# Will this change to a Trainium2 kernel pass its check?

The kernel runs 3 model parts in a row (gemma, jetmoe, whisper) on the 8 cores of one Trainium2 chip. It is written with Tile and Bass and kept as a source tree under src/, which a build step joins into one file. The check builds it, runs it in the instruction-level simulator with the race detector on, and compares the outputs with a reference. The source before the change passes.

## The change

~~~diff
--- a/src/common/exchange.py
+++ b/src/common/exchange.py
@@ -73,15 +73,16 @@
         every = [piece for parity in range(2) for _, pieces in moves(parity) for piece in pieces]
         self._sent(lane, 16, [src for _, src in every])
         self.cc.wait_inc(arrived, 16, acquire=[dst for dst, _ in every])
-    def to_root(self, parts):
+    def to_root(self, parts, everyone=False):
         arrivals = [self._begin(False)[0] for _ in parts]
         for core in arms(self.tc, [POOL]):
             for arrived, (slot, src, landing) in zip(arrivals, parts):
-                if core.rank:
+                if core.rank or everyone:
                     how = dict(dma_engine_mask=core.engines_to(0), **core.target(0))
                     self.cc.remote_dma(slot(core.rank), src, remote_sem=arrived, local_sem=None, **how)
-                else:
-                    self.cc.wait_inc(arrived, increments_to_root(), acquire=landing)
+            for arrived, (slot, src, landing) in zip(arrivals, parts):
+                if not core.rank:
+                    self.cc.wait_inc(arrived, increments_to_root(everyone), acquire=landing)
         self._sent()
     def _settle_oldest(self):
         lane = self.unread[0][0]
--- a/src/common/ring.py
+++ b/src/common/ring.py
@@ -10,9 +10,9 @@
         self.fed, self.freed, self.issued = sems.ring("fed", n), sems.get("freed"), sems.get("issued")
         self.n, self.pieces, self.slots = n, list(pieces), {}
         self.used = {}
-    def feed(self, name, numbers):
+    def feed(self, name, numbers, after=None):
         sync = self.nc.sync
-        with section(self.tc, name) as done:
+        with section(self.tc, name, after) as done:
             done(self.issued, 1, *(self.slots[slot] for slot in sorted({i % self.n for i in numbers})))
             sync.sem_inc(self.issued, 1)
             for i in numbers:
--- a/src/common/topology.py
+++ b/src/common/topology.py
@@ -24,11 +24,11 @@
     for arm in tc.SwitchCoreId(engines, n=ARMS):
         yield Core(arm)
 @cache
-def increments_to_root():
+def increments_to_root(everyone):
     sums = {}
     for i in range(ARMS):
         core = Core(ArmIdentity(i, n=ARMS))
-        if core.rank:
+        if core.rank or everyone:
             chip = (core.arm.node_id_4, core.arm.logical // N_CORES)
             sums[chip] = sums.get(chip, 0) + core.engines_to(0).bit_count()
     (total,) = set(sums.values())
--- a/src/gemma/down.py
+++ b/src/gemma/down.py
@@ -24,7 +24,7 @@
     k.ex_out.scatter_blocks(k.got[t][:], part[:])
 def finish(k, t):
     nc, r, got, pair = k.nc, k.r[t], k.got[t], k.pair
-    combine(nc, got[:, 0:4, :], got[:, 0:4, :], got[:, 4:8, :], ALU.add)
+    k.arrived = combine(nc, got[:, 0:4, :], got[:, 0:4, :], got[:, 4:8, :], ALU.add)
     combine(nc, pair[:], got[:, 0:2, :], got[:, 2:4, :], ALU.add)
     combine(nc, k.y2[:], pair[:, 0, :], pair[:, 1, :], ALU.add)
     nc.vector.tensor_tensor_reduce(
--- a/src/jetmoe/body.py
+++ b/src/jetmoe/body.py
@@ -36,21 +36,23 @@
         "squares:0 transpose:0 gather:0 take:0",
         "squares:1 transpose:1 gather:1 take:1 norms:0:2 preload:silu products:0",
         "activate:0 products:1 activate:1",
-        "squares:2 transpose:2 gather:2 take:2 norms:2:3 products:2 activate:2",
+        "squares:2 transpose:2 gather:2 take:2 norms:2:3 turn:0 turn:1 products:2 activate:2 turn:2",
     )
     play(k, order[step], STAGES)
+    if step == TB - 1:
+        k.hidden = shared_gather_send(k, slice(0, step * P))
 def last_tile(k):
     take_tile(k, TB - 1)
     play(k, f"norms:{TB - 1}:{TB} prepare_scales scales gathered:{ND - 1}:{ND}", STAGES)
+def connect_hidden(k):
+    k.hidden_tiles()
+    k.ex_hidden = open_exchange(k, [k.hs_all], 4, 0, "b", patient=False)
 def connect(k, following):
     k.received_tiles(following)
-    remote = [k.hs_all, k.s_recv, *k.y_recv, k.following]
+    remote = [k.s_recv, *k.y_recv, k.following]
     k.ex = open_exchange(k, remote, SENDS, 7, "a", patient=False)
 def shared_expert(k):
-    order = f"""
-        products:3 turn:0 gathered:0:4 turn:1 load_slots gathered:4:8 turn:2 gathered:8:{BLOCKS_BEFORE}
-    """
-    play(k, order, STAGES)
+    play(k, f"products:3 gathered:0:4 load_slots gathered:4:{BLOCKS_BEFORE}", STAGES)
 def gate_section(k, p):
     nc = k.nc
     with section(k.tc, "gate") as done:
@@ -100,11 +102,11 @@
 def routed_expert(k):
     p = k.p
     gate_section(k, p)
-    hidden = shared_gather_send(k)
+    k.hidden += shared_gather_send(k, slice((TB - 1) * P, TB * P))
     load_window_starts(k)
     up_start_section(k, p)
-    for arrival in hidden:
-        k.ex.arrive(arrival)
+    for arrival in k.hidden:
+        k.ex_hidden.arrive(arrival)
     up_section(k, p)
     k.free("hs_all")
 def overflow_check(k):
--- a/src/jetmoe/combine.py
+++ b/src/jetmoe/combine.py
@@ -24,21 +24,22 @@
         pairs = [(k.weigh[:, u, :], k.y_recv[i][:, u, cols]) for u in range(2)]
         accumulate(k.nc, ob, pairs, start=False, skip_group_check=True)
     for cols, ob, which in sum_places(k, g):
-        take(k.nc, which, k.near[i][0:OWN, 0, cols], ob)
+        take(k.nc, which, k.own[i][:, cols], ob)
 def collect(k):
-    def part(i, near, far):
+    def part(i, own, near, far):
         def slot(rank):
             if rank < IN_SBUF[i]:
                 return near[ts(rank % 2, OWN), rank // 2, :]
             return far[ts(rank - IN_SBUF[i], OWN), :]
-        return slot, near[0:OWN, 0, :], [near[:]] + ([far[:, :]] if far is not None else [])
+        return slot, own[:], [near[:]] + ([far[:, :]] if far is not None else [])
     look_back(k.nc, k.following, on=POOL)
-    k.ex_root.to_root([part(i, *both) for i, both in enumerate(zip(k.near, k.far))])
+    k.ex_root.to_root([part(i, *three) for i, three in enumerate(zip(k.own, k.near, k.far))], everyone=True)
+    k.free("own")
 def hand_on(k, i):
     cols, width = batch_columns(i), k.following.shape[1]
     if cols.start < width:
         n = min(cols.stop, width) - cols.start
-        hand_over(k.ex, k.following, k.near[i][0:OWN:TB, 0, 0:n], slice(cols.start, cols.start + n))
+        hand_over(k.ex, k.following, k.own[i][0:OWN:TB, 0:n], slice(cols.start, cols.start + n))
 def store(k):
     for core in arms(k.tc, [SP]):
         for i, (near, far) in enumerate(zip(k.near, k.far)) if core.rank == 0 else ():
--- a/src/jetmoe/config.py
+++ b/src/jetmoe/config.py
@@ -32,7 +32,7 @@
 SEND_BEHIND = 2 * N_PIECES + COMPLETE[0] + 1
 FSJ = FSL // 16
 DSL = D // N_CORES
-SENDS = 3 + len(BATCHES) + 2
+SENDS = 1 + len(BATCHES) + 2
 def batch_columns(i):
     first, (last, n) = GROUPS[BATCHES[i][0]][0], GROUPS[BATCHES[i][-1]]
     return slice(first * P, (last + n) * P)
--- a/src/jetmoe/layer.py
+++ b/src/jetmoe/layer.py
@@ -25,21 +25,22 @@
         self.squares = []
         self.sg_s = self.small("sg_s", [P, FSL], F32)
         self.hs = [self.tile(region, f"hs{b}", [P, FSL]) for b, region in enumerate(("small", "small", "more"))]
+    def hidden_tiles(self):
+        self.hsT, self.hs_all = self.tile("hsT", "hsT", [P, 2, T]), self.tile("hs_all", "hs_all", [P, FSJ, T])
     def received_tiles(self, following):
         self.free("gates")
         self.following = self.tile("next", "next_x", following)
         tile = self.tile
-        self.hs_all = tile("hs_all", "hs_all", [P, FSJ, T])
         self.s_recv = tile("s_recv", "s_recv", [OWN, D])
         self.y_recv = [tile("y_recv", f"y_recv{i}", [P, 2, batch_width(i)]) for i in range(len(BATCHES))]
-        self.hsT = tile("hsT", "hsT", [P, 2, T])
         self.hs_last = tile("last", "hs_last", [P, FSL])
         self.sg_last = tile("last", "sg_last", [P, FSL], F32)
         self.s_send = tile("s_send", "s_send", [P, TB, DSL])
     def finished_tiles(self):
-        self.near, self.far = [], []
+        self.own, self.near, self.far = [], [], []
         for i, in_sbuf in enumerate(IN_SBUF):
             n, rows = batch_width(i), T - in_sbuf * OWN
+            self.own.append(self.tile("own", f"own{i}", [OWN, n]))
             self.near.append(self.tile("near", f"near{i}", [P, in_sbuf // 2, n]))
             self.far.append(self.nc.dram_tensor(f"far{i}", [rows, n], BF16) if rows else None)
         self.finished = [*self.near, *(far[:, :] for far in self.far if far is not None)]
--- a/src/jetmoe/overflow.py
+++ b/src/jetmoe/overflow.py
@@ -115,8 +115,8 @@
 def replace_rows(k, total):
     for here, there in owned(k, total):
         k.nc.sync.dma_start(out=here, in_=there)
-    for i, near in enumerate(k.near):
-        k.nc.vector.tensor_copy(near[0:OWN, 0, :], k.dense_own[:, batch_columns(i)])
+    for i, own in enumerate(k.own):
+        k.nc.vector.tensor_copy(own[:], k.dense_own[:, batch_columns(i)])
     x = k.tile("dense", "dense_next", k.following.shape, F32)
     k.nc.sync.dma_start(out=x[:], in_=total[0 : x.shape[0], 0 : x.shape[1]])
     k.nc.vector.tensor_copy(k.following[:], x[:])
--- a/src/jetmoe/plan.py
+++ b/src/jetmoe/plan.py
@@ -15,6 +15,7 @@
     s_recv=area("H2", 0, 4096),
     y_recv=area("A B", 0, 8192),
     near=area("E", 0, 8704),
+    own=area("H2", 19520, 4096),
     sg=area("H2", 4736, 14784),
     hid=area("D1", 0, 7392),
     yw=area("D1", 7392, 8192),
--- a/src/jetmoe/shared.py
+++ b/src/jetmoe/shared.py
@@ -38,14 +38,14 @@
     copy = take(nc, ACT, k.hsT[0:FSB, 1, ts(b, P)], tb[0:FSB, P : 2 * P])
     if p is not None:
         copy.then_inc(p.tile3, 1)
-def shared_gather_send(k):
+def shared_gather_send(k, tokens):
     nj = P // 16
     return [
-        k.ex.everyone(
-            k.hs_all[:, js, :], src, "R (j i) f -> S (R i) j f", sizes={"j": js.stop - js.start}, tracked=False,
+        k.ex_hidden.everyone(
+            k.hs_all[:, js, tokens], src, "R (j i) f -> S (R i) j f", sizes={"j": js.stop - js.start}, tracked=False,
             later=True,
         )
-        for src, js in ((k.hsT[:, 0, :], slice(0, nj)), (k.hsT[0:FSB, 1, :], slice(nj, FSJ)))
+        for src, js in ((k.hsT[:, 0, tokens], slice(0, nj)), (k.hsT[0:FSB, 1, tokens], slice(nj, FSJ)))
     ]
 def shared_down_place(k):
     return k.bank[N_BANKS - 1][:, 512 - DSL : 512]
--- a/src/schedule.py
+++ b/src/schedule.py
@@ -30,9 +30,8 @@
         gemma_body.output(gemma, beside_output(gemma, moe, routing))
         jetmoe_body.last_tile(moe)
         store_rows(gemma, NT - 1)
-        feed(moe, (3, 11))
         gemma.ex_out.settle()
-        gemma.free("late", "rows", "sums", "pair", "got", "parts", "x1_own")
+        gemma.free("late", "rows", "sums", "pair", "parts", "x1_own")
         jetmoe_body.connect(moe, [P, TEXT_WIDTH])
         jetmoe_body.shared_expert(moe)
         moe.free("ws")
@@ -48,9 +47,9 @@
         moe.map.let_go()
         moe.free(*(region for region in moe.map.regions if region not in ("near", "next")))
         whisper_body.token_path(text, lambda: collect(moe), lambda: store_moe(moe))
-def feed(moe, slots, pieces=None):
+def feed(moe, slots, pieces=None, after=None):
     moe.slots(*slots)
-    moe.ring.feed(f"ring{slots[0]}", pieces or slots)
+    moe.ring.feed(f"ring{slots[0]}", pieces or slots, after)
 def beside_units(moe, routing):
     def between(n):
         if n == NT:
@@ -77,6 +76,10 @@
             moe.x_own = gemma.own
             moe.input_tiles()
             gemma.spare = spare_columns(moe)
+        elif t == NT + 1:
+            gemma.free("got")
+            feed(moe, (3, 11), after=gemma.arrived)
+            jetmoe_body.connect_hidden(moe)
         elif t == NT + 2:
             store_rows(gemma, 2)
         if t >= NT - 1:
--- a/src/whisper/loads.py
+++ b/src/whisper/loads.py
@@ -33,7 +33,6 @@
     k.w_cv = [tile("w_cv", f"w_cv{n}", [P, 5, 320]) for n in range(2)]
     k.mem += [tile("memT", "mem3", [P, D])] + [tile("frames_last", f"mem{f}", [P, D]) for f in (4, 5)]
     k.w_oO = tile("frames_last", "w_oO", [P, N_CORES, CW])
-    k.w_cq = tile("w_cq", "w_cq", [P, NK, CW])
     memr = tiles_of(ins["mem"][:, :])
     wck, wcv = runs(ins["w_ck"][:, :]), runs(ins["w_cv"][:, :])
     wo = ins["w_o"][:, :].rearrange("(i r) c -> r i c", r=320)
@@ -47,11 +46,13 @@
     w_o += [load(k.w_oC, mid, k.w_oC[:].rearrange("p q c -> p (q c)"))]
     k.stream.section("ld_whisper", [mem(0), *halves(k.w_ck, wck), mem(1), *qkv])
     k.next_loads = [*w_o, mem(2), mem(3)]
-    k.middle_loads = [[mem(4), load(k.w_cq, runs(ins["w_cq"][:, :])), mem(5)], halves(k.w_cv, wcv)]
+    k.middle_loads = [[mem(4), mem(5)], halves(k.w_cv, wcv)]
 def next_loads(k):
     k.stream.section("ld_whisper2", k.next_loads, after=k.mark["x"], in_flight=lambda i: IN_FLIGHT)
 def late_weights(k):
     ins = k.ins
+    k.w_cq = k.tile("w_cq", "w_cq", [P, NK, CW])
+    k.middle_loads[0].insert(1, load(k.w_cq, runs(ins["w_cq"][:, :])))
     k.w_coO = k.tile("w_out", "w_coO", [P, N_CORES, CW])
     k.w_coC = k.tile("w_out", "w_coC", [64, 4, CW])
     wco = ins["w_co"][:, :].rearrange("(i r) c -> r i c", r=320)
~~~

## Review

Nothing has been read yet. The change moves the hidden-state gather into its own exchange, adds an own region in H2, and moves a ring feed earlier. Which files does src/ hold?

~~~text
$ wc -l src/*
     1 src/NAME
   206 src/build.py
    77 src/common/arena.py
    36 src/common/constants.py
   113 src/common/exchange.py
    24 src/common/hw.py
    52 src/common/norms.py
    34 src/common/order.py
    54 src/common/products.py
    28 src/common/program.py
    72 src/common/ring.py
    27 src/common/softmax.py
    41 src/common/stream.py
    47 src/common/sync.py
    47 src/common/topology.py
    48 src/common/vectors.py
    32 src/gemma/attention.py
    99 src/gemma/body.py
    29 src/gemma/config.py
    54 src/gemma/down.py
   104 src/gemma/layer.py
    52 src/gemma/loads.py
    47 src/gemma/mlp.py
    58 src/gemma/oproj.py
    32 src/gemma/plan.py
    82 src/gemma/qkv.py
   131 src/jetmoe/body.py
    49 src/jetmoe/combine.py
    52 src/jetmoe/config.py
    57 src/jetmoe/dispatch.py
    57 src/jetmoe/down.py
    55 src/jetmoe/layer.py
    31 src/jetmoe/loads.py
   122 src/jetmoe/overflow.py
    41 src/jetmoe/plan.py
   139 src/jetmoe/route.py
    64 src/jetmoe/routed.py
    71 src/jetmoe/shared.py
    11 src/main.py
    84 src/schedule.py
   131 src/whisper/body.py
    72 src/whisper/columns.py
    25 src/whisper/config.py
    76 src/whisper/cross_attn.py
    95 src/whisper/cross_kv.py
    48 src/whisper/cross_q.py
    31 src/whisper/layer.py
    65 src/whisper/loads.py
   109 src/whisper/mlp.py
    26 src/whisper/plan.py
    94 src/whisper/self_attn.py
    74 src/whisper/vectors.py
  3306 total
~~~

The listing answered the question: src/ holds 3306 lines in all, in the folders gemma, jetmoe, whisper and common and in four files at the top. Which byte ranges do the regions of src/jetmoe/plan.py occupy?

~~~text
$ cat -n src/jetmoe/plan.py | sed -n '1,41p'
1	from src.common.arena import SLOT, area
2	from src.common.hw import ACT, DVE
3	REGIONS = dict(
4	    gates=area("A", 4416, 160),
5	    small=area("H1", 0, 2 * SLOT),
6	    ws=area("D2", 4608, 11264),
7	    hT=area("D0", 4768 + SLOT, 5376),
8	    last=area("C", 2 * SLOT, 1056),
9	    more=area("H2", 4096, 640),
10	    xT=area("D1", 0, 16384),
11	    hsT=area("D1", 16384, 2048),
12	    s_send=area("D2", 2 * SLOT, 2048),
13	    hs_all=area("F", 0, 11264),
14	    next=area("F", 11264, 2560),
15	    s_recv=area("H2", 0, 4096),
16	    y_recv=area("A B", 0, 8192),
17	    near=area("E", 0, 8704),
18	    sg=area("H2", 4736, 14784),
19	    hid=area("D1", 0, 7392),
20	    yw=area("D1", 7392, 8192),
21	    y_send=area("F G", 13920, 8192),
22	    slot0=area("H1", 2 * SLOT, SLOT),
23	    slot1=area("C", 0, SLOT),
24	    slot2=area("C", SLOT, SLOT),
25	    slot3=area("D0", 4768, SLOT),
26	    slot4=area("D3", 0, SLOT),
27	    slot5=area("D3", SLOT, SLOT),
28	    slot6=area("H0", 0, SLOT),
29	    slot7=area("H0", SLOT, SLOT),
30	    slot8=area("H0", 2 * SLOT, SLOT),
31	    slot9=area("D2", 0, SLOT),
32	    slot10=area("D2", SLOT, SLOT),
33	    slot11=area("E", 0, SLOT),
34	    dense=area("C"),
35	    dense_w=area("H1", 2 * SLOT, SLOT),
36	)
37	BANKS = dict(route=6, weigh=7)
38	DOWN_BANKS = ((0, 3), (3, 3), (6, 3), (9, 3), (12, 2), (14, 2))
39	CUT_BANKS = ({DVE: 0, ACT: 1}, {DVE: 2, ACT: 3}, {DVE: 4}, {ACT: 5})
40	TURN_BANKS = ((6, 7), (6, 7), (0, 1), (4, 5))
41	SUM_BANKS = ({DVE: 2, ACT: 3}, {DVE: 6, ACT: 7}, {DVE: 0}, {ACT: 1})
~~~

The plan puts hs_all at F 0. Which gemma regions, got above others, share bytes with slot3, slot11, hsT and hs_all?

~~~text
$ cat -n src/gemma/plan.py | sed -n '1,32p'
1	from src.common.arena import SLOT, area
2	REGIONS = dict(
3	    late=area("A", 0, 4416),
4	    rows=area("B"),
5	    mid=area("C"),
6	    x=area("D0"),
7	    xT=area("D1"),
8	    w_in=area("D2"),
9	    mix=area("D3"),
10	    wo=area("E"),
11	    h2=area("F"),
12	    wr=area("G"),
13	    w0=area("H0"),
14	    w1=area("H1"),
15	    w2=area("H2"),
16	    w_down=area("D0 D1 D2", 0, 41472),
17	    x1_own=area("D2", 15872, 2304),
18	    hid=area("E"),
19	    sums=area("C", 2 * SLOT, 1152),
20	    pair=area("H2", 0, 2304),
21	    got=area("F"),
22	    parts=area("G"),
23	    own=area("D0", 0, 4608),
24	    next=area("H2", 4736, 18432),
25	)
26	BANKS = dict(
27	    xT=(0, 1, 6), rot=7, k=2, v=3, q=(4, 5), scores=6, pT=1, mix=7,
28	    gain_a=3, row=(5, 1, 1, 1), y=(2, 3), sum_y=0, x1T=0, r2=6,
29	    gate=(4, 2), up=(5, 3),
30	    gate_pipe=(0, 2, 4), up_pipe=(1, 3, 5),
31	    y2=(0, 1, 2, 3, 4, 5), sum_y2=7,
32	)
~~~

got, hid and w_down share bytes with hs_all, slot11 and hsT: the gemma plan puts w_down over D0, D1 and part of D2, which covers slot3 and hsT; hid shares E with slot11. Where are w_down and hid freed relative to the callback between(NT + 1)?

~~~text
$ cat -n src/gemma/body.py | sed -n '40,99p'
40	    load_tables(k)
41	    k.program.rank(ACT)
42	    k.c.make_zeros()
43	    keep_warm(k, 9, 7)
44	    k.c.make_identity()
45	    make_mask(k)
46	    k.ga = one_plus(k, "mid", "ga", k.ga_raw[:], [P, KD])
47	    k.c.make_identity32()
48	    play(k, "x:0 stats:0 warm:4:4 xx:1 stats:1 scale:0", STAGES)
49	def attention(k):
50	    k.steps = steps = tokens(k, q=project_q, a=attend, o=output_projection)
51	    for u in range(2):
52	        steps |= {f"k{u}": project_k(k, u), f"v{u}": project_v(k, u), f"rot{u}": rotary_tables(k, u)}
53	    order = """
54	        k0* v0* xx:2 xx:3 stats:2 stats:3 rot0 k1* rot0* rotate:0 scale:1 v1* rot1
55	        q0* rot1* q1 a0 q1* a0 q2 a1 a0* rotate:1 q2* a1 q3 q3 gains a1* a2 q3* o0 a2 a3 o0* a2*
56	    """
57	    play(k, order, STAGES, steps)
58	def projection_and_norm(k):
59	    order = """
60	        share:0:y a3 o1 a3* o1* load_up share:1:y warm:4:6 residual:0 o2 input:0 share:0:x o2* residual:1 o3 share:2:y
61	        input:1 share:1:x o3*
62	    """
63	    play(k, order, STAGES, k.steps)
64	def first_units(k):
65	    k.hidden_tiles()
66	    steps = tokens(k, s=mlp_scale) | {f"u{t}": gate_up(k, 0, t, t) for t in range(NT)}
67	    order = """
68	        u0 share:3:y residual:2 u0 input:2 share:2:x residual:3 u0 s0 input:3 share:3:x load_second u1 s0* u0* u1 s1 u1
69	        s1* u1* u2 u2 u2 s2
70	    """
71	    play(k, order, STAGES, steps)
72	    load_gate_up(k, 2, None)
73	    load_down(k)
74	    load_owned_gain(k)
75	    play(k, "u3 s2* u2* u3 s3 u3 s3* u3*", STAGES, steps)
76	    k.ex.settle()
77	    k.free("w0", "mix")
78	def other_units(k, between):
79	    for n in range(NT, 3 * NT):
80	        g, t = divmod(n, NT)
81	        gate_up_pipeline(k, g, t, n)
82	        if n == 2 * NT - 1:
83	            k.free("w1")
84	        between(n)
85	def output(k, between):
86	    k.output_tiles()
87	    make_gain(k)
88	    k.ex_out = open_exchange(k, [k.x1_own, *k.got, *k.next], 2 * NT + 1, 4, "c")
89	    send_x1(k)
90	    ends = [finish(k, t) for t in range(NT)]
91	    for t in range(NT):
92	        down(k, t, {1: ends[t - 2 : t - 1], 2: ends[t - 1 : t]} if t else {})
93	        between(t)
94	    run(ends[NT - 2])
95	    between(NT)
96	    run(ends[NT - 1], 1)
97	    between(NT + 1)
98	    run(ends[NT - 1])
99	    between(NT + 2)
~~~

gemma/body.py calls between(NT + 1) after one step of the last finish, and between(NT + 2) at the end. The changed play calls sit in src/jetmoe/body.py. Which step index does each output turn carry?

~~~text
$ cat -n src/jetmoe/body.py | sed -n '1,80p'
1	from src.common.exchange import open_exchange
2	from src.common.hw import ACT, AF, DVE, N_BANKS, N_CORES, P
3	from src.common.order import play
4	from src.common.ring import Reader
5	from src.common.sync import section
6	from src.jetmoe.combine import finish_sums, hand_on, send_rows, start_sums
7	from src.jetmoe.config import (
8	    BATCHES, BLOCKS_BEFORE, COMPLETE, DOWN, E, ND, N_GROUPS, N_PIECES, SEND_BEHIND, SENDS, TB,
9	)
10	from src.jetmoe.dispatch import (
11	    evacuate_gathered, evacuate_tile, gather_tile, norm_scales, slot_scales, slot_scales_prepare, sum_squares,
12	    transpose_tile,
13	)
14	from src.jetmoe.down import copy_rows, cut_windows, down_pieces, turn_windows
15	from src.jetmoe.overflow import recompute_dense
16	from src.jetmoe.route import load_slots_in_use, load_window_starts
17	from src.jetmoe.routed import (
18	    Projection, activate_gate, gate_projection, multiply_up, up_projection_rest, up_projection_start,
19	)
20	from src.jetmoe.shared import (
21	    shared_activate, shared_gather_send, shared_products, shared_rows_exchange, shared_turn, take_shared_rows,
22	)
23	def preload(k, function):
24	    k.nc.scalar.preload_act_table(dict(silu=AF.Silu)[function])
25	def gathered_blocks(k, first, end):
26	    evacuate_gathered(k, range(first, end))
27	STAGES = dict(
28	    preload=preload, squares=sum_squares, transpose=transpose_tile, gather=gather_tile, take=evacuate_tile,
29	    norms=norm_scales, prepare_scales=slot_scales_prepare, scales=slot_scales, gathered=gathered_blocks,
30	    products=shared_products, activate=shared_activate, turn=shared_turn, load_slots=load_slots_in_use,
31	)
32	def take_tile(k, b):
33	    play(k, f"squares:{b} transpose:{b} gather:{b} take:{b}{':1' * (b == TB - 1)}", STAGES)
34	def early_tiles(k, step):
35	    order = (
36	        "squares:0 transpose:0 gather:0 take:0",
37	        "squares:1 transpose:1 gather:1 take:1 norms:0:2 preload:silu products:0",
38	        "activate:0 products:1 activate:1",
39	        "squares:2 transpose:2 gather:2 take:2 norms:2:3 products:2 activate:2",
40	    )
41	    play(k, order[step], STAGES)
42	def last_tile(k):
43	    take_tile(k, TB - 1)
44	    play(k, f"norms:{TB - 1}:{TB} prepare_scales scales gathered:{ND - 1}:{ND}", STAGES)
45	def connect(k, following):
46	    k.received_tiles(following)
47	    remote = [k.hs_all, k.s_recv, *k.y_recv, k.following]
48	    k.ex = open_exchange(k, remote, SENDS, 7, "a", patient=False)
49	def shared_expert(k):
50	    order = f"""
51	        products:3 turn:0 gathered:0:4 turn:1 load_slots gathered:4:8 turn:2 gathered:8:{BLOCKS_BEFORE}
52	    """
53	    play(k, order, STAGES)
54	def gate_section(k, p):
55	    nc = k.nc
56	    with section(k.tc, "gate") as done:
57	        k.shape_reg = nc.tensor.shape_register(0)
58	        nc.tensor.move_shape([k.shape_reg], [[(1, k.n_slots)]])
59	        shared_activate(k, TB - 1, p)
60	        evacuate_gathered(k, range(BLOCKS_BEFORE, ND - 1), signal=p.blocks)
61	        gate_projection(k, p)
62	        activate_gate(k, p)
63	        used = [k.hsT, k.hs_last, k.sg_last, k.rstd, k.c.ident, k.sg, k.hT, k.gT, k.slot_rstd, *k.bank]
64	        done(p.tile3, 4, *used, *k.ring.read())
65	def up_start_section(k, p):
66	    with section(k.tc, "up_start") as done:
67	        p.up = Projection(k, p, 1)
68	        up_projection_start(k, p)
69	        done(p.started, 1, k.hT, *k.bank, *k.ring.read())
70	def up_section(k, p):
71	    with section(k.tc, "up") as done:
72	        up_projection_rest(k, p)
73	        take_shared_rows(k, p)
74	        multiply_up(k, p)
75	        done(p.sent, TB, k.s_send, k.hs_all, k.wsd)
76	        done(p.summed, TB, k.hid, k.c.zeros, *k.bank, *k.ring.read())
77	        done(p.upped, N_BANKS, k.sg, k.hT)
78	def down_section(k, p):
79	    with section(k.tc, "down") as done:
80	        for i, groups in enumerate(BATCHES):
~~~

early_tiles step 3 now turns three blocks and sends. got is freed at between(NT + 1): which steps of finish in gemma/down.py still read got after that?

~~~text
$ cat -n src/gemma/down.py | sed -n '1,54p'
1	from src.common.exchange import hand_over_blocks
2	from src.common.hw import ACT, ALU, DVE, P, SP, ts
3	from src.common.norms import power
4	from src.common.order import run
5	from src.common.products import accumulate, combine, product, scaled_sum, take
6	from src.common.topology import arms
7	from src.common.vectors import one_plus
8	from src.gemma.config import CHUNKS, COLS, D, EPS, FC, NT, OWN
9	TAKES = (DVE, ACT, DVE, ACT, ACT)
10	def send_x1(k):
11	    k.ex_out.scatter_rows(k.x1_own[:], k.x1[:])
12	def make_gain(k):
13	    k.g_m2 = one_plus(k, "late", "g_m2", k.g_m2_raw[:], [P, COLS])
14	def down(k, t, beside):
15	    part = k.parts[t % 2]
16	    if t >= 2:
17	        k.ex_out.release(part)
18	    for c, (lo, hi) in enumerate(CHUNKS):
19	        y = k.psum("y2", [P, hi - lo], turn=len(CHUNKS) * t + c)
20	        accumulate(k.nc, y[:], [(k.hid[t, n // 3][:, n % 3, :], k.w_down[n][:, lo:hi]) for n in range(FC // P)])
21	        take(k.nc, TAKES[c], part[:, lo:hi], y[:])
22	        for end in beside.get(c, ()):
23	            run(end, 1)
24	    k.ex_out.scatter_blocks(k.got[t][:], part[:])
25	def finish(k, t):
26	    nc, r, got, pair = k.nc, k.r[t], k.got[t], k.pair
27	    combine(nc, got[:, 0:4, :], got[:, 0:4, :], got[:, 4:8, :], ALU.add)
28	    combine(nc, pair[:], got[:, 0:2, :], got[:, 2:4, :], ALU.add)
29	    combine(nc, k.y2[:], pair[:, 0, :], pair[:, 1, :], ALU.add)
30	    nc.vector.tensor_tensor_reduce(
31	        out=k.rows_out[t][:], in0=k.y2[:], in1=k.y2[:], scale=1.0 / D, scalar=0.0, op0=ALU.mult, op1=ALU.add,
32	        accum_out=r[:, 8:9],
33	    )
34	    combine(nc, k.y2[:], k.y2[:], k.g_m2[:], ALU.mult)
35	    yield
36	    if k.spare is None:
37	        ps, how = k.psum("sum_y2", [P, 1])[:], {}
38	    else:
39	        ps, how = k.spare[:, t : t + 1], dict(start=False, skip_group_check=True)
40	    product(nc, ps, k.same[:].rearrange("p c i -> p (c i)"), r[:, 8:9], **how)
41	    nc.vector.tensor_scalar_add(r[:, 4:5], ps, EPS)
42	    power(nc, r[:, 5:6], r[:, 4:5], k.c.minus_half[:])
43	    scaled_sum(nc, k.rows_out[t][:], k.y2[:], r[:, 5:6], k.x1_own[:, t, :])
44	    hand_over_blocks(k.ex_out, k.next[t][:], k.rows_out[t][:])
45	    k.stream.store((k.own_rows[ts(t, P), :], k.rows_out[t][:]))
46	def store(k, t):
47	    for core in arms(k.tc, [SP]):
48	        if core.rank == 0:
49	            k.stream.store((k.out[ts(t, P), :], k.next[t][:]))
50	def keep_own(k):
51	    k.nc.vector.memset(k.own[:], 0.0)
52	    for t in range(NT):
53	        rows = k.own[32 * t : 32 * t + OWN, :].rearrange("i (c f) -> i c f", f=COLS)
54	        k.stream.store((rows, k.own_rows[ts(t, P), :].rearrange("(c i) f -> i c f", i=OWN)))
~~~

finish reads got in the lines above its first yield, before between(NT + 1). In what order does src/gemma/layer.py free hid and w_down and place own, next and got?

~~~text
$ cat -n src/gemma/layer.py | sed -n '48,104p'
48	        self.v = [tile("w1", f"v{u}", [P, 2, 2, P]) for u in range(2)]
49	        self.tmp_k = [tile("w1", f"tmp_k{i}", [P, 2, 256]) for i in range(2)]
50	        self.tmp_q = [tile("w1", f"tmp_q{i}", [P, 2, P]) for i in range(2)]
51	        self.q_raw = [tile("w1", f"q_raw{i}", [P, 2, P]) for i in range(2)]
52	        self.qT = [tile("w2", f"qT{t}", [P, 2, P]) for t in range(NT)]
53	        self.mix = [tile("w2", f"mix{t}", [P, 2, P]) for t in range(NT)]
54	        self.att = [
55	            {
56	                "th": tile("w2", f"th{i}", [P, 384], F32),
57	                "p": tile("w2", f"p{i}", [P, 384]),
58	                "pT": tile("w2", f"pT{i}", [P, 3, P]),
59	                "st": tile("mid", f"st{i}", [P, 8], F32),
60	            }
61	            for i in range(2)
62	        ]
63	        self.yg = [tile("w2", f"yg{t}", [P, COLS], F32) for t in range(NT)]
64	        self.junk = tile("late", "junk", [P, COLS])
65	        self.junk_x = tile("w2", "junk_x", [P, D])
66	        for name in ("sx", "sx_eps", "ra"):
67	            setattr(self, name, tile("mid", name, [P, NT], F32))
68	    def mlp_tiles(self):
69	        tile = self.tile
70	        self.row, self.rows = tile("mid", "row", [P, P], F32), tile("mid", "rows", [P, P], F32)
71	        self.shares = [tile("mid", f"shares{t}", [P, N_CORES, 1], F32) for t in range(NT)]
72	        self.added = [tile("mid", f"added{t}", [P, N_CORES + 1], F32) for t in range(NT)]
73	        self.r = [tile("late", f"r{t}", [P, 9], F32) for t in range(NT)]
74	        self.x1 = tile("late", "x1", [P, NT, COLS])
75	        self.x1T = [(tile("mid", f"x1T{t}", [P, 2, P]), tile("mid", f"x1r{t}", [16, 2, P])) for t in range(NT)]
76	        self.r2 = tile("mid", "r2", [P, NT, P], F32)
77	        self.diag = tile("mid", "diag", [P, 2, P])
78	        gate = tile("mid", "gate", [P, 3, P], F32)
79	        self.gu = [
80	            {"gate": gate, "gelu": tile("mid", f"gelu{i}", [P, 3, P]), "up": tile("mid", f"up{i}", [P, 3, P])}
81	            for i in range(2)
82	        ]
83	    def hidden_tiles(self):
84	        self.free("wo")
85	        self.hid = {(t, g): self.tile("hid", f"hid{t}{g}", [P, 3, P]) for t in range(NT) for g in range(NG)}
86	    def output_tiles(self):
87	        self.free("h2", "w2", "wr", "mid")
88	        tile = self.tile
89	        self.x1_own = tile("x1_own", "x1_own", [P, NT, COLS])
90	        self.got = [tile("got", f"got{t}", [P, N_CORES, COLS]) for t in range(NT)]
91	        self.parts = [tile("parts", f"part{i}", [P, D]) for i in range(2)]
92	        self.y2, self.pair = tile("sums", "y2", [P, COLS], F32), tile("pair", "pair", [P, 2, COLS], F32)
93	        self.next = [tile("next", f"next{t}", [P, D]) for t in range(NT)]
94	        self.rows_out = [tile("rows", f"row_out{t}", [P, COLS]) for t in range(NT)]
95	        token = tile("rows", "token", [P, OWN], F32)
96	        self.nc.vector.tensor_reduce(
97	            out=token[:], in_=self.c.ident32[:].rearrange("p (c i) -> p i c", i=OWN), axis=AX, op=ALU.add
98	        )
99	        self.same = tile("rows", "same", [P, N_CORES, OWN], F32)
100	        every = token[:].rearrange("p (c i) -> p c i", c=1).to_broadcast([P, N_CORES, OWN])
101	        take(self.nc, DVE, self.same[:], every)
102	    def own_tile(self):
103	        self.free("w_down", "hid")
104	        self.own = self.tile("own", "own", [P, D])
~~~

own_tile frees w_down and hid; with the reads of got, both are closed in placement. The banks of the early turns are still open, and hsT is now placed by connect_hidden. Which banks do shared_turn and the products use?

~~~text
$ cat -n src/jetmoe/shared.py | sed -n '1,71p'
1	from src.common.hw import ACT, AF, ALU, BF16, N_BANKS, N_CORES, P, ts
2	from src.common.products import accumulate, take, transpose_all
3	from src.jetmoe.config import DSL, FSA, FSB, FSJ, FSL, ND, STRIDE, TB
4	def shared_bank(k, b):
5	    return k.bank[(0, 7)[b % 2]]
6	def shared_products(k, b):
7	    out = shared_bank(k, b)[:, 0 : 2 * FSL].rearrange("p (n f) -> p n f", n=2)
8	    accumulate(k.nc, out, [(k.xT[:, j, ts(b, P)], k.ws[:, :, j, :]) for j in range(ND)])
9	def shared_activate(k, b, p=None):
10	    nc, bank = k.nc, shared_bank(k, b)
11	    rs = k.rstd[:, b : b + 1]
12	    def by_block(ap):
13	        return ap.rearrange("p (i j) -> p j i", j=FSJ)
14	    sg, hs = (k.sg_s, k.hs[b]) if p is None else (k.sg_last, k.hs_last)
15	    act = nc.scalar.activation(sg[:], bank[:, 0:FSL], AF.Silu, scale=rs)
16	    if p is not None:
17	        act.then_inc(p.tile3, 1)
18	        nc.vector.wait_ge(p.tile3, 1)
19	    mult = nc.vector.scalar_tensor_tensor(
20	        hs[:].rearrange("p (j i) -> p j i", j=FSJ), by_block(bank[:, FSL : 2 * FSL]), rs, by_block(sg[:]),
21	        ALU.mult, ALU.mult,
22	    )
23	    if p is not None:
24	        mult.then_inc(p.tile3, 1)
25	def turned_place(k):
26	    return k.bank[6][:].bitcast(BF16)[:, 2 * (STRIDE + 2) : 2 * (STRIDE + 2) + 2 * P]
27	def shared_turn(k, b, p=None):
28	    nc, tb, hs = k.nc, turned_place(k), k.hs[b] if p is None else k.hs_last
29	    if p is not None:
30	        nc.tensor.wait_ge(p.tile3, 2)
31	    turn = transpose_all(
32	        nc, k.c.ident[:], [(tb[:, 0:P], hs[:, 0:FSA]), (tb[0:FSB, P : 2 * P], hs[:, FSA:FSL])]
33	    )
34	    if p is not None:
35	        turn.then_inc(p.tile3, 1)
36	        nc.scalar.wait_ge(p.tile3, 3)
37	    take(nc, ACT, k.hsT[:, 0, ts(b, P)], tb[:, 0:P])
38	    copy = take(nc, ACT, k.hsT[0:FSB, 1, ts(b, P)], tb[0:FSB, P : 2 * P])
39	    if p is not None:
40	        copy.then_inc(p.tile3, 1)
41	def shared_gather_send(k):
42	    nj = P // 16
43	    return [
44	        k.ex.everyone(
45	            k.hs_all[:, js, :], src, "R (j i) f -> S (R i) j f", sizes={"j": js.stop - js.start}, tracked=False,
46	            later=True,
47	        )
48	        for src, js in ((k.hsT[:, 0, :], slice(0, nj)), (k.hsT[0:FSB, 1, :], slice(nj, FSJ)))
49	    ]
50	def shared_down_place(k):
51	    return k.bank[N_BANKS - 1][:, 512 - DSL : 512]
52	def shared_down_products(k, p, b):
53	    for j in range(FSJ):
54	        mm = k.nc.tensor.matmul(
55	            shared_down_place(k), k.hs_all[:, j, ts(b, P)], k.wsd[:, j, :],
56	            start=False, stop=j == FSJ - 1, skip_group_check=True,
57	        )
58	        p(mm, *[p.summed] * (j == FSJ - 1))
59	def take_shared_rows(k, p):
60	    nc = k.nc
61	    for b in range(TB):
62	        nc.scalar.wait_ge(p.summed, b + 1)
63	        copy = take(nc, ACT, k.s_send[:, b, :], shared_down_place(k))
64	        if b < TB - 1:
65	            copy.then_inc(p.taken, 1)
66	            nc.scalar.wait_ge(p.taken, b + 1)
67	            copy = nc.scalar.activation(shared_down_place(k), k.c.zero_columns(DSL), AF.Copy)
68	        copy.then_inc(p.sent, 1)
69	def shared_rows_exchange(k):
70	    rows = k.s_recv[:].rearrange("m (r f) -> m r f", r=N_CORES)
71	    k.ex.everyone(rows, k.s_send[:], rearrange="R (S i) b f -> S (i b) R f", tracked=False)
~~~

shared_turn writes columns of bank 6 behind STRIDE. What else does src/jetmoe/dispatch.py keep in bank 6 during the earlier turns, spare_columns included?

~~~text
$ cat -n src/jetmoe/dispatch.py | sed -n '1,57p'
1	from src.common.hw import ACT, ALU, BF16, DVE, F32, P, ts
2	from src.common.norms import power, square_sum
3	from src.common.products import accumulate, take, take_blocks, transpose_all
4	from src.common.ring import Sums, spans
5	from src.common.sync import no_wait
6	from src.common.vectors import feature_blocks, split_high_low
7	from src.jetmoe.config import CAP, D, EPS, ND, PER_BANK, STRIDE, TB
8	def sum_squares(k, b):
9	    junk = k.hT[:].rearrange("p j s -> p (j s)")[:, 0:D]
10	    k.squares.append(square_sum(k.nc, k.x[b], k.ssq[:, b : b + 1], junk))
11	def norm_scales(k, first, end):
12	    tiles = slice(first, end)
13	    k.nc.vector.tensor_scalar(
14	        out=k.ssq[:, tiles], in0=k.ssq[:, tiles], scalar1=1.0 / D, scalar2=EPS, op0=ALU.mult, op1=ALU.add
15	    )
16	    power(k.nc, k.rstd[:, tiles], k.ssq[:, tiles], k.c.minus_half[:].to_broadcast([P, end - first]))
17	def half_bank(k, h):
18	    return k.bank[(0, 7)[h]][:].bitcast(BF16).rearrange("p (j t) -> p j t", j=ND // 2)
19	def transpose_tile(k, b):
20	    x = feature_blocks(k.x[b], ND)
21	    transpose_all(k.nc, k.c.ident[:], [(half_bank(k, j // 8)[:, j % 8, :], x[:, j, :]) for j in range(ND)])
22	def evacuate_tile(k, b, *act):
23	    for h in range(2):
24	        js, which = ts(h, ND // 2), ACT if h in act else DVE
25	        take_blocks(k.nc, which, k.xT[:, js, ts(b, P)], half_bank(k, h), k.gT[:, js], wide=which == DVE)
26	def gathered(k):
27	    return Sums(k.bank[1:], spans(ND + 2, PER_BANK), CAP, STRIDE)
28	def spare_columns(k):
29	    return gathered(k)[ND + 1]
30	def gather_tile(k, b):
31	    sums, x = gathered(k), feature_blocks(k.x[b], ND)
32	    for j in range(ND):
33	        k.nc.tensor.matmul(
34	            sums[j], x[:, j, :], k.pick[:, b, :],
35	            start=b == 0 and sums.opens(j), stop=b == TB - 1, skip_group_check=True,
36	        )
37	def slot_scales_prepare(k):
38	    terms = [k.small(name, [P, TB]) for name in ("rs_hi", "rs_lo")]
39	    split_high_low(k.nc, [term[:] for term in terms], k.rstd[:])
40	    k.rs_wide = k.small("rs_wide", [P, 2, TB, P])
41	    for n, term in enumerate(terms):
42	        take(k.nc, DVE, k.rs_wide[:, n], term[:].rearrange("p (b o) -> p b o", o=1).to_broadcast([P, TB, P]))
43	def slot_scales(k):
44	    out = gathered(k)[ND + 1]
45	    accumulate(k.nc, out, [(k.rs_wide[:, n // TB, n % TB, :], k.pick[:, n % TB, :]) for n in range(2 * TB)])
46	    k.slot_rstd = k.small("slot_rstd", [P, CAP], F32)
47	    take(k.nc, DVE, k.slot_rstd[:], out)
48	def evacuate_gathered(k, js, signal=None):
49	    for j in js:
50	        done = k.nc.vector.scalar_tensor_tensor(
51	            k.hT[:, j, :], gathered(k)[j], k.gT[:, j : j + 1], k.slot_rstd[:], ALU.mult, ALU.mult
52	        )
53	        if signal is not None:
54	            done.then_inc(signal, 1)
55	            continue
56	        for square in k.squares:
57	            no_wait(k.tc, done, square, "the slots' scales come from the squares already")
~~~

The turn writes bank 6 while gather products of later tiles still accumulate there. Where do transpose_all, accumulate and the start flags stand, and what value has STRIDE?

~~~text
$ grep -rnE 'STRIDE|def transpose_all|start=|spare|is_transpose|def combine|return nc|input_tiles|def take' src
src/jetmoe/dispatch.py:7:from src.jetmoe.config import CAP, D, EPS, ND, PER_BANK, STRIDE, TB
src/jetmoe/dispatch.py:27:    return Sums(k.bank[1:], spans(ND + 2, PER_BANK), CAP, STRIDE)
src/jetmoe/dispatch.py:28:def spare_columns(k):
src/jetmoe/dispatch.py:35:            start=b == 0 and sums.opens(j), stop=b == TB - 1, skip_group_check=True,
src/jetmoe/down.py:5:from src.jetmoe.config import CAP, COMPLETE, DOWN, GROUPS, NF, N_GROUPS, PER_BANK, STRIDE, WIN, in_batch
src/jetmoe/down.py:9:    return Sums(k.bank, DOWN_BANKS, CAP, STRIDE)
src/jetmoe/down.py:28:            mm = slots_matmul(k, sums[blk], w, k.hid[:, fb, :], fb == 0, start=start, stop=last)
src/jetmoe/body.py:32:def take_tile(k, b):
src/jetmoe/config.py:17:STRIDE = 170
src/jetmoe/layer.py:20:    def input_tiles(self):
src/jetmoe/shared.py:3:from src.jetmoe.config import DSL, FSA, FSB, FSJ, FSL, ND, STRIDE, TB
src/jetmoe/shared.py:26:    return k.bank[6][:].bitcast(BF16)[:, 2 * (STRIDE + 2) : 2 * (STRIDE + 2) + 2 * P]
src/jetmoe/shared.py:56:            start=False, stop=j == FSJ - 1, skip_group_check=True,
src/jetmoe/shared.py:59:def take_shared_rows(k, p):
src/jetmoe/routed.py:6:    BLOCKS_BEFORE, BLOCKS_PER_PIECE, CAP, ND, NF, N_PIECES, PER_BANK, STRIDE, TB, UP_START,
src/jetmoe/routed.py:24:            mm = slots_matmul(k, sums[f], piece[:, ts(at, P)], k.hT[:, j, :], j == 0, start=start, stop=last)
src/jetmoe/routed.py:29:    return Sums(k.bank, spans(NF, PER_BANK), CAP, STRIDE)
src/jetmoe/combine.py:25:        accumulate(k.nc, ob, pairs, start=False, skip_group_check=True)
src/whisper/cross_attn.py:57:        fl = dict(start=first and n == 0, stop=last and n == len(tiles) - 1)
src/whisper/cross_kv.py:24:        return accumulate(k.nc, cell["ps"][:], pairs, start=half == 0, stop=half == 1)
src/whisper/cross_kv.py:42:                    rhs=k.memT[:, a, frames(f + b)], start=a == 0, stop=a == NK - 1,
src/whisper/cross_kv.py:54:        return accumulate(k.nc, cell["ps"][:], pairs, start=half == 0, stop=half == 1)
src/whisper/mlp.py:71:        return nc.tensor.matmul(
src/whisper/mlp.py:72:            dn[b][:, j - lo, :], lhsT=k.w_down[:, m, j::NK], rhs=k.hid[:, m, :], start=m == 0 and j == lo,
src/whisper/mlp.py:97:        k.nc.tensor.matmul(ps[:, j::NK], lhsT=k.Y3[:, T * j : T * j + T], rhs=k.every16[:], start=True, stop=True)
src/whisper/columns.py:33:        nc.tensor.matmul(yps[m][:], lhsT=w[:, m::2], rhs=act, start=n == 0, stop=n == len(tiles) - 1)
src/whisper/columns.py:44:        nc.tensor.matmul(gr[:, 0:T], lhsT=raw[:, m, :], rhs=raw[:, m, :], start=m == 0, **fl)
src/whisper/columns.py:45:        nc.tensor.matmul(gr[:, T : T + 1], lhsT=raw[:, m, :], rhs=k.c.ones[0:80, 0:1], start=False, **fl)
src/schedule.py:10:from src.jetmoe.dispatch import spare_columns
src/schedule.py:78:            moe.input_tiles()
src/schedule.py:79:            gemma.spare = spare_columns(moe)
src/gemma/down.py:36:    if k.spare is None:
src/gemma/down.py:39:        ps, how = k.spare[:, t : t + 1], dict(start=False, skip_group_check=True)
src/gemma/layer.py:11:        self.spare = None
src/gemma/qkv.py:45:    accumulate(nc, ps[:], pairs[9:], start=False)
src/gemma/qkv.py:77:        accumulate(nc, ps[:, h, :], pairs[9:], start=False)
src/gemma/oproj.py:27:    k.projected = accumulate(k.nc, y[:], pairs[8:], start=False)
src/common/products.py:3:def accumulate(nc, out, pairs, start=True, stop=True, **how):
src/common/products.py:6:        last = nc.tensor.matmul(out, lhsT, rhs, start=start and n == 0, stop=stop and n == len(pairs) - 1, **how)
src/common/products.py:10:def transpose_all(nc, ident, moves):
(56 lines in all)
~~~

gathered takes 18 places, 3 a bank at STRIDE 170 likely: block 15, unused place 16 and spare 17 lie in bank 6. turn:0 to turn:2 now write bank 6 before gather:3, which accumulates block 15 with start false. What do the docs/ say about the start flag and transposes: does it mark a whole bank or the written bytes?

~~~text
$ grep -rnE '(zero region|2 ?KB|2 ?KiB|whole bank|same bank|pending.zero|accumulation group|start=True|accumulate flag).*(start|transpose|bank|matmul|zero)' docs
(library or docs, not printed)
~~~

Lines 14, 126, 156 and 166 of docs/trainium-docs/memories/02-psum.md say that a start clears the marks of the whole bank on the quadrants written, and a later accumulating product then overwrites. Does the page treat a transpose as such a start, and does the group check raise here?

~~~text
$ cat -n docs/trainium-docs/memories/02-psum.md | sed -n '105,175p'
(library or docs, not printed)
~~~

The page answered: lines 136 and 139 say that on trn2 transposing 2-byte elements on the PE clears the marks of the bank as a start does, and line 169 that products with skip_group_check escape the group check. Still open: PER_BANK was not printed, and semaphore reuse on stream b was not read. Does the check end in wrong values?

## Verdict

1. The change sends hidden tokens early, moves turn:0 to turn:2 before the last tile, gives the root sources tiles in a region own, and feeds slots 3 and 11 earlier.
2. got is read above finish's first yield (gemma/down.py 27-28), before hs_all is placed; w_down and hid are freed in own_tile (layer.py 103). Placement is closed.
3. Semaphores: hidden needs 4 sends and reserves 4. Reuse on stream b was not read and stays open.
4. The risk that weighs most is bank 6. gathered uses bank[1:] with STRIDE 170, likely three places a bank, so block 15 lies in bank 6. Its products start at tile 0 (dispatch.py 35) and accumulate with start false through gather:3.
5. Before, last_tile ran gather:3 and evacuated block 15 ahead of every turn. Now turn:0 to turn:2 stand between gather:2 and gather:3, and turned_place is bank 6 over all partitions.
6. On trn2 transposing 2-byte elements on the PE clears the bank's has_written bits as a start does, over the quadrants written (02-psum.md 127, 139), so gather:3 overwrites block 15 and loses tiles 0 to 2. skip_group_check silences the group check (169). Result: wrong values.

Forecast: wrong values.

## The check

~~~text
tile_stack_gemma_jetmoe_whisper_b.py: 50 modules, 3161 lines
Relative error of output 0 in the simulator: 8.000e-03
Relative error of output 1 in the simulator: 7.321e-02
Relative error of output 2 in the simulator: 9.621e-02
E   AssertionError: relative error 7.321042e-02 > 2e-2 in output 1
E   assert 0.07321042216498563 < 0.02
1 failed
~~~

## Finding the cause

The output answered yes: output 1 has error 7.321e-02, and output 2 stands at 9.621e-02. The constants that place block 15 in bank 6 were not printed. What are PER_BANK, CAP, FSL and the rest in src/jetmoe/config.py?

~~~text
$ cat -n src/jetmoe/config.py | sed -n '1,38p'
1	from src.common.hw import EIGHT, N_CORES, P
2	T = 512
3	TB = T // P
4	D = 2048
5	ND = D // P
6	E = 8
7	F = 2816
8	NF = F // P
9	FS = 1408
10	FSL = FS // N_CORES
11	FSA, FSB = P, FSL - P
12	OWN = T // N_CORES
13	ROWS = OWN // TB
14	EPS = 1e-5
15	CAP = 168
16	WIN = 32
17	STRIDE = 170
18	PER_BANK = 3
19	UNIT = 2048
20	PIECE = 2 * UNIT
21	N_PIECES = ND * F // PIECE
22	BLOCKS_PER_PIECE = PIECE // P
23	RING = 12
24	UP_START = 10
25	BLOCKS_BEFORE = 11
26	GROUPS = ((0, 6), (6, 6), (12, 2), (14, 2))
27	N_GROUPS = len(GROUPS)
28	BATCHES = ((0,), (1,), (2, 3))
29	IN_SBUF = (2, 4, 8)
30	DOWN = [(r, 2, 0, 12) for r in range(0, 22, 2)] + [(r, n, 12, 4) for r, n in ((0, 6), (6, 6), (12, 6), (18, 4))]
31	COMPLETE = (10, 10, 14, 14)
32	SEND_BEHIND = 2 * N_PIECES + COMPLETE[0] + 1
33	FSJ = FSL // 16
34	DSL = D // N_CORES
35	SENDS = 1 + len(BATCHES) + 2
36	def batch_columns(i):
37	    first, (last, n) = GROUPS[BATCHES[i][0]][0], GROUPS[BATCHES[i][-1]]
38	    return slice(first * P, (last + n) * P)
~~~

The constants were asked for just before. A bank that no open sum uses is wanted for the three early turns. Which lines over the whole of src/jetmoe touch k.bank, turned_place or shared_turn?

~~~text
$ grep -rnE 'bank\[|k\.bank|self\.bank|\.hold\(|half_bank|turned_place|shared_turn|shared_bank' src/jetmoe
src/jetmoe/dispatch.py:17:def half_bank(k, h):
src/jetmoe/dispatch.py:18:    return k.bank[(0, 7)[h]][:].bitcast(BF16).rearrange("p (j t) -> p j t", j=ND // 2)
src/jetmoe/dispatch.py:21:    transpose_all(k.nc, k.c.ident[:], [(half_bank(k, j // 8)[:, j % 8, :], x[:, j, :]) for j in range(ND)])
src/jetmoe/dispatch.py:25:        take_blocks(k.nc, which, k.xT[:, js, ts(b, P)], half_bank(k, h), k.gT[:, js], wide=which == DVE)
src/jetmoe/dispatch.py:27:    return Sums(k.bank[1:], spans(ND + 2, PER_BANK), CAP, STRIDE)
src/jetmoe/down.py:9:    return Sums(k.bank, DOWN_BANKS, CAP, STRIDE)
src/jetmoe/down.py:47:        tb = k.bank[b][:].bitcast(BF16)
src/jetmoe/down.py:56:    src, dst = k.bank[TURN_BANKS[g][u]][:].bitcast(BF16)[:, 0 : n * P], k.y_send[i][:, u, at : at + n * P]
src/jetmoe/body.py:21:    shared_activate, shared_gather_send, shared_products, shared_rows_exchange, shared_turn, take_shared_rows,
src/jetmoe/body.py:30:    products=shared_products, activate=shared_activate, turn=shared_turn, load_slots=load_slots_in_use,
src/jetmoe/body.py:65:        used = [k.hsT, k.hs_last, k.sg_last, k.rstd, k.c.ident, k.sg, k.hT, k.gT, k.slot_rstd, *k.bank]
src/jetmoe/body.py:71:        done(p.started, 1, k.hT, *k.bank, *k.ring.read())
src/jetmoe/body.py:78:        done(p.summed, TB, k.hid, k.c.zeros, *k.bank, *k.ring.read())
src/jetmoe/body.py:84:        done(p.rows[N_GROUPS - 1], 2, k.yw, k.c.ident, k.hid, *k.bank)
src/jetmoe/layer.py:23:        self.bank = self.map.hold(range(N_BANKS), [P, 512])
src/jetmoe/overflow.py:77:        tb = k.bank[j % 2][:].bitcast(BF16)[:, 0:P]
src/jetmoe/overflow.py:86:        ps = k.bank[2 * m + 2][:, 0:P]
src/jetmoe/overflow.py:96:    ps = k.bank[6][:, 0:CHUNK]
src/jetmoe/overflow.py:110:        ps = k.bank[c][0:OWN, :]
src/jetmoe/shared.py:4:def shared_bank(k, b):
src/jetmoe/shared.py:5:    return k.bank[(0, 7)[b % 2]]
src/jetmoe/shared.py:7:    out = shared_bank(k, b)[:, 0 : 2 * FSL].rearrange("p (n f) -> p n f", n=2)
src/jetmoe/shared.py:10:    nc, bank = k.nc, shared_bank(k, b)
src/jetmoe/shared.py:15:    act = nc.scalar.activation(sg[:], bank[:, 0:FSL], AF.Silu, scale=rs)
src/jetmoe/shared.py:20:        hs[:].rearrange("p (j i) -> p j i", j=FSJ), by_block(bank[:, FSL : 2 * FSL]), rs, by_block(sg[:]),
src/jetmoe/shared.py:25:def turned_place(k):
src/jetmoe/shared.py:26:    return k.bank[6][:].bitcast(BF16)[:, 2 * (STRIDE + 2) : 2 * (STRIDE + 2) + 2 * P]
src/jetmoe/shared.py:27:def shared_turn(k, b, p=None):
src/jetmoe/shared.py:28:    nc, tb, hs = k.nc, turned_place(k), k.hs[b] if p is None else k.hs_last
src/jetmoe/shared.py:51:    return k.bank[N_BANKS - 1][:, 512 - DSL : 512]
src/jetmoe/routed.py:8:from src.jetmoe.shared import shared_down_products, shared_turn
src/jetmoe/routed.py:29:    return Sums(k.bank, spans(NF, PER_BANK), CAP, STRIDE)
src/jetmoe/routed.py:36:        shared_turn(k, TB - 1, p)
src/jetmoe/combine.py:13:        yield slice(at + n * width, at + (n + 1) * width), k.bank[b][0:OWN, 0:width], which
~~~

The users of the banks were asked for just before. Any place for the early turns has to fit the tile that input_tiles holds. How does src/jetmoe/layer.py hold the banks?

~~~text
$ cat -n src/jetmoe/layer.py | sed -n '1,56p'
1	from src.common.hw import BF16, F32, N_BANKS, N_CORES, P
2	from src.common.program import Layer
3	from src.common.ring import Ring
4	from src.common.sync import Signals
5	from src.jetmoe.config import (
6	    BATCHES, CAP, D, DSL, FSJ, FSL, IN_SBUF, ND, NF, N_GROUPS, OWN, PIECE, RING, T, TB, batch_width,
7	)
8	from src.jetmoe.loads import weight_pieces
9	from src.jetmoe.plan import BANKS, REGIONS
10	class Jetmoe(Layer):
11	    def __init__(self, program, out, x_rows):
12	        super().__init__(program, "jetmoe", out, REGIONS, BANKS)
13	        self.x, self.x_rows, self.x_own = None, x_rows, None
14	        self.p = Pipeline(self)
15	        self.ring = Ring(program, RING, weight_pieces(self.ins))
16	    def small(self, name, shape, dtype=BF16):
17	        return self.tile("small", name, shape, dtype)
18	    def slots(self, *numbers):
19	        self.ring.slots |= {i: self.tile(f"slot{i}", f"ring{i}", [P, PIECE]) for i in numbers}
20	    def input_tiles(self):
21	        self.hT = self.tile("hT", "hT", [P, ND, CAP])
22	        self.xT = self.tile("xT", "xT", [P, ND, T])
23	        self.bank = self.map.hold(range(N_BANKS), [P, 512])
24	        self.ssq, self.rstd = self.small("ssq", [P, TB], F32), self.small("rstd", [P, TB], F32)
25	        self.squares = []
26	        self.sg_s = self.small("sg_s", [P, FSL], F32)
27	        self.hs = [self.tile(region, f"hs{b}", [P, FSL]) for b, region in enumerate(("small", "small", "more"))]
28	    def hidden_tiles(self):
29	        self.hsT, self.hs_all = self.tile("hsT", "hsT", [P, 2, T]), self.tile("hs_all", "hs_all", [P, FSJ, T])
30	    def received_tiles(self, following):
31	        self.free("gates")
32	        self.following = self.tile("next", "next_x", following)
33	        tile = self.tile
34	        self.s_recv = tile("s_recv", "s_recv", [OWN, D])
35	        self.y_recv = [tile("y_recv", f"y_recv{i}", [P, 2, batch_width(i)]) for i in range(len(BATCHES))]
36	        self.hs_last = tile("last", "hs_last", [P, FSL])
37	        self.sg_last = tile("last", "sg_last", [P, FSL], F32)
38	        self.s_send = tile("s_send", "s_send", [P, TB, DSL])
39	    def finished_tiles(self):
40	        self.own, self.near, self.far = [], [], []
41	        for i, in_sbuf in enumerate(IN_SBUF):
42	            n, rows = batch_width(i), T - in_sbuf * OWN
43	            self.own.append(self.tile("own", f"own{i}", [OWN, n]))
44	            self.near.append(self.tile("near", f"near{i}", [P, in_sbuf // 2, n]))
45	            self.far.append(self.nc.dram_tensor(f"far{i}", [rows, n], BF16) if rows else None)
46	        self.finished = [*self.near, *(far[:, :] for far in self.far if far is not None)]
47	    def routed_tiles(self):
48	        self.free("xT")
49	        self.sg = self.tile("sg", "sg", [P, NF, CAP], F32)
50	        self.hid = self.tile("hid", "hid", [P, NF, CAP])
51	        self.yw = self.tile("yw", "yw", [P, ND, 2, N_CORES, 16])
52	        self.y_send = [self.tile("y_send", f"y_send{i}", [P, 2, batch_width(i)]) for i in range(len(BATCHES))]
53	class Pipeline(Signals):
54	    def __init__(self, k):
55	        names = ("started", "tile3", "blocks", "gated", "upped", "filled", "summed", "taken", "sent", "spent")
56	        super().__init__(k.sems, *names, **dict.fromkeys(("full", "cut", "turned", "rows"), N_GROUPS))
~~~

The holding of the banks was asked for just before. The failing run printed relative errors for the outputs. Does check.log name any race, conflict or warning besides the assertion on output 1?

~~~text
$ grep -rnE 'Race|race|conflict|uninit|Error|error|warn' check.log
28:E   AssertionError: relative error 7.321042e-02 > 2e-2 in output 1
~~~

The grep of check.log printed no race, just the assertion on output 1; config.py prints PER_BANK 3 and CAP 168, so block 15 lies in bank 6 with the turned columns. The grep showed bank 7 used for half of the blocks in transpose_tile, for the odd products and for shared_down_place. Does a place in bank 7 for the early turns restore the outputs?

The assertion names output 1, relative error 7.321e-02. PER_BANK is 3 and gathered starts at bank 1, so places 15 to 17 lie in bank 6. gather_tile sets start for block 15 at tile 0 and adds tiles 1 to 3 with start false. turned_place in shared.py line 26 is bank 6 too. The change moved turn:0, turn:1 and turn:2 into early_tiles step 3, ahead of gather:3 in last_tile. The first transpose of each turn writes 2-byte elements to all 128 partitions, which on trn2 clears the written marks of bank 6, so gather:3 overwrites block 15 instead of adding, and the contributions of tiles 0 to 2 are lost. Before, block 15 was evacuated ahead of each turn. Output 2 likely errs because it starts from rows of output 1.

~~~diff
--- a/src/jetmoe/shared.py
+++ b/src/jetmoe/shared.py
@@ -22,10 +22,10 @@
     )
     if p is not None:
         mult.then_inc(p.tile3, 1)
-def turned_place(k):
-    return k.bank[6][:].bitcast(BF16)[:, 2 * (STRIDE + 2) : 2 * (STRIDE + 2) + 2 * P]
+def turned_place(k, bank):
+    return k.bank[bank][:].bitcast(BF16)[:, 2 * (STRIDE + 2) : 2 * (STRIDE + 2) + 2 * P]
 def shared_turn(k, b, p=None):
-    nc, tb, hs = k.nc, turned_place(k), k.hs[b] if p is None else k.hs_last
+    nc, tb, hs = k.nc, turned_place(k, 7 if p is None else 6), k.hs[b] if p is None else k.hs_last
     if p is not None:
         nc.tensor.wait_ge(p.tile3, 2)
     turn = transpose_all(
~~~

The check likely passes: bank 7 holds no open sum between take:2 and transpose:3, so gather:3 adds block 15 onto the sums of tiles 0 to 2, and outputs 1 and 2 likely fall below the limit of 2e-2. The last turn keeps bank 6 inside the gate section.

~~~text
tile_stack_gemma_jetmoe_whisper_b.py: 50 modules, 3161 lines
Relative error of output 0 in the simulator: 8.000e-03
Relative error of output 1 in the simulator: 9.049e-03
Relative error of output 2 in the simulator: 1.021e-02
1 passed
~~~

The fix was run again with one part left out at a time (lines of the changed kernel):
- src/jetmoe/shared.py:25: needed; without it: E   TypeError: jetmoe_shared__turned_place() takes 1 positional argument but 2 were given
- src/jetmoe/shared.py:28: needed; without it: E   TypeError: jetmoe_shared__turned_place() missing 1 required positional argument: 'bank'

## Why

In src/jetmoe/body.py the change moved turn:0, turn:1 and turn:2 ahead of gather:3. With PER_BANK 3, block 15 of the gathered sums lies in bank 6, which turned_place in src/jetmoe/shared.py also named. By 02-psum.md, on trn2 transposing 2-byte elements on the PE clears has_written across the bank, on the 32-partition quadrants written, as start=True does; a start=False matmul then replaces the old value where the bit is clear. So gather:3 dropped block 15's sums of tiles 0 to 2. The changed kernel gave error 7.321e-02 in output 1; with just the early turns in bank 7 it gave 9.049e-03 and passed. No run printed block 15.

In these runs, turns into bank 6 between gather:2 and gather:3 failed, while turns into bank 6 after block 15's evacuation held.

Read before the verdict: src/jetmoe/plan.py:1-41, src/gemma/plan.py:1-32, src/gemma/body.py:40-99, src/jetmoe/body.py:1-80, src/gemma/down.py:1-54, src/gemma/layer.py:48-104, src/jetmoe/shared.py:1-71, src/jetmoe/dispatch.py:1-57, docs/trainium-docs/memories/02-psum.md:105-175.
